# Will this change to a Trainium2 kernel pass its check?

The kernel runs 3 model parts in a row (whispe, codegen350, persimmon) on the 8 cores of one Trainium2 chip. It is written with Tile and Bass and kept as a source tree under src/, which a build step joins into one file. The check builds it, runs it in the instruction-level simulator with the race detector on, and compares the outputs with a reference. The source before the change passes.

## The change

~~~diff
--- a/src/codegen350/order.py
+++ b/src/codegen350/order.py
@@ -15,7 +15,8 @@
     heads(K, 0)
     K.pool.wait_ge(*quadnorm.arrived(K, 4))
     before.deal(K, 2)
-    fuse.chunk(K, 2)
+    for k in (2, 3, 4):
+        fuse.chunk(K, k)
     heads(K, 1)
     before_out.send(K, 0)
     before_out.send(K, 1)
@@ -30,7 +31,7 @@
     ffn.gelu(K, 1, 1)
     K.act.preload_act_table_set("exp_and_others")
     K.pe.wait_ge(S.ve, 2)
-    scores.maxima_row(K, HEADS, 3, 1)
+    scores.maxima_row(K, HEADS, 3, 1, on_dve=True)
     ffn.hidden(K, 1, 0, 0)
     qkv.wait_heads(K)
     softmax.piece(K, HEADS, 3, 1, 0)
@@ -56,13 +57,12 @@
     softmax.piece(K, HEADS, 4, 0, 0)
     softmax.piece(K, HEADS, 4, 0, 1)
     before_out.add(K, 2)
-    for k in (3, 4):
-        fuse.chunk(K, k)
     K.pool.wait_ge(S.r_p[3][1], exchange.HERE)
     before_out.send(K, 2)
     softmax.values(K, HEADS, 4, 0, 0)
     softmax.values(K, HEADS, 4, 0, 1)
     ffn.mixed(K, 0)
+    fuse.chunk(K, 5)
     ffn.hidden(K, 0, 0, 0)
     ffn.hidden(K, 0, 0, 1)
     out.add(K, 1)
@@ -77,7 +77,7 @@
     quadnorm.turn(K, 5, 2)
     for T in range(2):
         ffn.down(K, 0, 1, T)
-    for k in (5, 6, 7):
+    for k in (6, 7):
         fuse.chunk(K, k)
     K.pool.wait_ge(*quadnorm.arrived(K, 5))
     for n in range(2):
--- a/src/common/scores.py
+++ b/src/common/scores.py
@@ -31,7 +31,7 @@
     K.dve.wait_ge(S.sc, u - 3)
     i = 2 * h + T
     K.dve.tensor_reduce(out=m.mcol[:, r % 2, i : i + 1], in_=out[:, 0 : A.keys], axis=AX.X, op=ALU.max, negate=True).then_inc(S.mx, 1)
-def maxima_row(K, A, r, b, bank=None):
+def maxima_row(K, A, r, b, bank=None, on_dve=False):
     S, m, n = K.sem, K.mem, A.piece0[r]
     out = m.bank(4 + n % 2 if bank is None else bank).bitcast(BF)[64:65, 0:512]
     K.pe.wait_ge(S.mx, 4 * r + 4)
@@ -40,6 +40,7 @@
     for i in range(4):
         ins = K.pe.transpose(out[:, 128 * i : 128 * i + 128], m.mcol[:, r % 2, i : i + 1], m.ident[:])
     ins.then_inc(S.mr, 1)
-    K.act.wait_ge(S.mr, r + 1)
-    K.act.copy(out=m.qa[64:65, :, block(b)], in_=out.rearrange("o (h q) -> o h q", h=2)).then_inc(S.mq, 1)
+    eng = K.dve if on_dve else K.act
+    eng.wait_ge(S.mr, r + 1)
+    (K.dve.tensor_copy if on_dve else K.act.copy)(out=m.qa[64:65, :, block(b)], in_=out.rearrange("o (h q) -> o h q", h=2)).then_inc(S.mq, 1)
 
--- a/src/persimmon/loads.py
+++ b/src/persimmon/loads.py
@@ -1,7 +1,8 @@
 from src.common.kit import row
 from src.common.stream import gated
 from src.persimmon.config import DOWN
-BEHIND = {4: "r_p11", 8: "r_h3", 11: "r_h4", 25: "r_p31", 28: "r_h5"}
+BACKGROUND = 13
+BEHIND = {13: "r_h4", 28: "r_h5"}
 def loads(K):
     S, m, w = K.sem, K.mem, lambda n: K.ins["persimmon_" + n]
     wu = w("w_up").rearrange("(f j p u) n -> p (f j) u n", f=2, j=4, u=2)
--- a/src/persimmon/order.py
+++ b/src/persimmon/order.py
@@ -4,8 +4,9 @@
 from src.persimmon import ffn, fuse, out
 def layer(K):
     fuse.bias_rows(K)
+    consts.warm(K, 20, 2)
     fuse.bias_sum(K)
-    consts.warm(K, 24, 0)
+    consts.warm(K, 8, 2)
     for m in range(8):
         ffn.up(K, m)
         if m % 2:
--- a/src/schedule.py
+++ b/src/schedule.py
@@ -23,7 +23,9 @@
     stream.stream(K, first.load("wo2"), whispe_weights[2:])
     stream.stream(K, first.load("xq0"), first_loads.own_tokens(K))
     stream.stream(K, second.load("wq"), second_loads.loads(K))
-    stream.stream(K, third.load("wu0"), third_loads.loads(K))
+    last_weights, at = third_loads.loads(K), third_loads.BACKGROUND
+    stream.stream(K, third.load("wu0"), last_weights[:at], depth=2)
+    stream.stream(K, third.load("wu0") + at, last_weights[at:])
     K.sp.wait_ge(*quadnorm.arrived(K, 5))
     landed_rows(K, K.sp, (0, 1), K.sem.got0)
 def finish(K):
--- a/src/whispe/order.py
+++ b/src/whispe/order.py
@@ -91,9 +91,12 @@
     for step, *what in steps:
         step(*what)
 def blocks(K):
+    K.pe.wait_ge(K.sem.tq4, 2)
+    consts.warm(K, 10, 0)
     oproj.turn(K, 1)
+    consts.warm(K, 5, 0)
     oproj.project(K, 1)
-    K.pe.wait_ge(K.sem.tq4, 2)
+    consts.warm(K, 14, 0)
     for m in range(4):
         ffn.up(K, 0, m)
         if m == 0:
@@ -117,10 +120,10 @@
             fuse.chunk(K, m // 2)
     tables.widen(K)
     ffn.down_first(K, 1)
+    pieces(K, 1)
+    deal(K, 1)
     out.add(K, 0)
     next_norm.read(K, 0)
-    pieces(K, 1)
-    deal(K, 1)
     quadnorm.combine(K, 3)
     next_norm.finish(K, 0)
     fuse.columns(K)
~~~

## Review

The diff moves fuse.chunk calls in src/codegen350/order.py ahead of other work and moves one maxima_row copy from the activation engine to the vector engine. The diff has four hunks in that file. What stands before and after the moved chunks and the maxima_row call?

~~~text
$ cat -n src/codegen350/order.py | sed -n '1,80p'
1	from src.codegen350 import ffn, out, qkv
2	from src.codegen350.config import HEADS
3	from src.common import exchange, quadnorm, scores, softmax
4	from src.persimmon import fuse
5	from src.persimmon import norm as next_norm
6	from src.whispe import order as before
7	from src.whispe import out as before_out
8	def layer(K):
9	    S = K.sem
10	    ffn.up(K, 0, 0)
11	    ffn.gelu(K, 0, 0)
12	    quadnorm.turn(K, 4, 1)
13	    ffn.up(K, 0, 1)
14	    ffn.gelu(K, 0, 1)
15	    heads(K, 0)
16	    K.pool.wait_ge(*quadnorm.arrived(K, 4))
17	    before.deal(K, 2)
18	    fuse.chunk(K, 2)
19	    heads(K, 1)
20	    before_out.send(K, 0)
21	    before_out.send(K, 1)
22	    ffn.up(K, 1, 0)
23	    ffn.gelu(K, 1, 0)
24	    K.pe.wait_ge(S.rr, 4)
25	    K.pe.wait_ge(S.ev, 6)
26	    K.pe.wait_ge(S.hs, 5)
27	    scores.score_half(K, HEADS, 3, 1, 0, banks=(5, 6))
28	    scores.score_half(K, HEADS, 3, 1, 1, after=12)
29	    ffn.up(K, 1, 1)
30	    ffn.gelu(K, 1, 1)
31	    K.act.preload_act_table_set("exp_and_others")
32	    K.pe.wait_ge(S.ve, 2)
33	    scores.maxima_row(K, HEADS, 3, 1)
34	    ffn.hidden(K, 1, 0, 0)
35	    qkv.wait_heads(K)
36	    softmax.piece(K, HEADS, 3, 1, 0)
37	    softmax.piece(K, HEADS, 3, 1, 1)
38	    ffn.hidden(K, 1, 1, 0)
39	    softmax.values(K, HEADS, 3, 1, 0)
40	    softmax.piece(K, HEADS, 3, 1, 2)
41	    ffn.hidden(K, 1, 0, 1)
42	    softmax.values(K, HEADS, 3, 1, 1)
43	    softmax.piece(K, HEADS, 3, 1, 3)
44	    ffn.hidden(K, 1, 1, 1)
45	    softmax.values(K, HEADS, 3, 1, 2)
46	    softmax.values(K, HEADS, 3, 1, 3)
47	    ffn.mixed(K, 1)
48	    scores.score_half(K, HEADS, 4, 0, 0, banks=(5, 6))
49	    ffn.turn_mix(K, 1)
50	    scores.score_half(K, HEADS, 4, 0, 1, banks=(5, 6))
51	    for n in range(2):
52	        for T in range(2):
53	            ffn.down(K, 1, n, T)
54	        ffn.deal(K, 1, n)
55	    scores.maxima_row(K, HEADS, 4, 0)
56	    softmax.piece(K, HEADS, 4, 0, 0)
57	    softmax.piece(K, HEADS, 4, 0, 1)
58	    before_out.add(K, 2)
59	    for k in (3, 4):
60	        fuse.chunk(K, k)
61	    K.pool.wait_ge(S.r_p[3][1], exchange.HERE)
62	    before_out.send(K, 2)
63	    softmax.values(K, HEADS, 4, 0, 0)
64	    softmax.values(K, HEADS, 4, 0, 1)
65	    ffn.mixed(K, 0)
66	    ffn.hidden(K, 0, 0, 0)
67	    ffn.hidden(K, 0, 0, 1)
68	    out.add(K, 1)
69	    next_norm.read(K)
70	    ffn.turn_mix(K, 0)
71	    ffn.hidden(K, 0, 1, 0)
72	    quadnorm.combine(K, 5)
73	    next_norm.finish(K)
74	    ffn.hidden(K, 0, 1, 1)
75	    ffn.down(K, 0, 0, 0)
76	    ffn.down(K, 0, 0, 1)
77	    quadnorm.turn(K, 5, 2)
78	    for T in range(2):
79	        ffn.down(K, 0, 1, T)
80	    for k in (5, 6, 7):
~~~

Lines 18, 33, 59 and 80 of src/codegen350/order.py show the fuse chunks that move and the row copy ahead of softmax.piece. The moved calls come from src/persimmon/fuse.py, imported at line 4. Which engine runs fuse.chunk, which tiles and loads does it read, and what does it count or wait on?

~~~text
$ cat -n src/persimmon/fuse.py | sed -n '1,80p'
1	from src.common.kit import ACT, ALU
2	from src.common.stream import landed
3	from src.persimmon.config import load
4	GAIN, BIAS, UP = 8, 16, 4
5	def chunk(K, c):
6	    S, m = K.sem, K.mem
7	    j, u = divmod(c, 2)
8	    K.act.wait_ge(*landed(K, load(f"wu{8 + c}")))
9	    if c >= 2:
10	        K.act.wait_ge(S.fu, c - 1)
11	    tmp = m.tmp3[:, c % 2, :]
12	    K.act.activation(out=tmp, in_=m.wu3[:, 8 + c, :], func=ACT.Copy, scale=m.colb[:, u, GAIN + 4 + j : GAIN + 5 + j]).then_inc(S.fa, 1)
13	    K.dve.wait_ge(*landed(K, load(f"wu{c}")))
14	    if c == 0:
15	        K.dve.wait_ge(S.zp, 3)
16	    K.dve.wait_ge(S.fa, c + 1)
17	    g0 = m.colb[:, u, GAIN + j : GAIN + j + 1]
18	    K.dve.scalar_tensor_tensor(out=m.w3[:, c, :], in0=m.wu3[:, c, :], scalar=g0, in1=tmp, op0=ALU.mult, op1=ALU.add).then_inc(S.fu, 1)
19	def columns(K):
20	    m = K.mem
21	    src = m.colb[:, 0:2, BIAS : BIAS + 8].rearrange("p u r -> p r u").unsqueeze(3).broadcast_to([128, 8, 2, 32])
22	    K.dve.tensor_copy(out=m.bcol[:].rearrange("p (r u) x -> p r u x", u=2), in_=src).then_inc(K.sem.bc, 1)
23	def bias_rows(K):
24	    S, m = K.sem, K.mem
25	    K.pe.wait_ge(S.bc, 1)
26	    K.pe.wait_ge(S.mq, 5)
27	    K.pe.wait_ge(S.ge, 20)
28	    for n in range(2):
29	        for s in range(4):
30	            for g in range(4):
31	                c = 4 * s + g
32	                if n == 0:
33	                    K.pe.wait_ge(*landed(K, load(f"wu{c}")))
34	                ins = K.pe.matmul(
35	                    m.bank(n)[32 * g : 32 * g + 32], lhsT=m.bcol[:, c, :], rhs=m.wu3[:, c, 512 * n : 512 * n + 512], start=s == 0, stop=s == 3
36	                )
37	        ins.then_inc(S.br, 1)
38	    for n in range(2):
39	        K.act.wait_ge(S.br, n + 1)
40	        K.act.copy(out=m.brow[:, 512 * n : 512 * n + 512], in_=m.bank(n)).then_inc(S.be, 1)
41	def bias_sum(K):
42	    S, m, out = K.sem, K.mem, K.mem.bank(7)[:, 0:8]
43	    K.pe.wait_ge(S.be, 2)
44	    for t in range(8):
45	        ins = K.pe.matmul(out[:, t : t + 1], lhsT=m.brow[:, 128 * t : 128 * t + 128], rhs=m.ones[:, 0:1], start=True, stop=True)
46	    ins.then_inc(S.bs, 1)
47	    K.dve.wait_ge(S.bs, 1)
48	    up = m.colb[:, 2:4, UP : UP + 4].rearrange("p v r -> p r v")
49	    K.dve.scalar_tensor_tensor(
50	        out=m.bup3[:].rearrange("p (r v) -> p r v", v=2), in0=out.rearrange("p (r v) -> p r v", v=2), scalar=1.0 / 32, in1=up, op0=ALU.mult, op1=ALU.add
51	    ).then_inc(S.bu, 1)
~~~

Lines 8 to 18 of src/persimmon/fuse.py answer the question: the activation engine scales wu3 into tmp3 and the vector engine writes w3, each waiting on landed loads. Chunks 3 to 5 thus need w3 space and wu loads earlier. The diff also removes gates in src/persimmon/loads.py. In which order are the tiles loaded there, and which entries carry a gate?

~~~text
$ cat -n src/persimmon/loads.py | sed -n '1,60p'
1	from src.common.kit import row
2	from src.common.stream import gated
3	from src.persimmon.config import DOWN
4	BEHIND = {4: "r_p11", 8: "r_h3", 11: "r_h4", 25: "r_p31", 28: "r_h5"}
5	def loads(K):
6	    S, m, w = K.sem, K.mem, lambda n: K.ins["persimmon_" + n]
7	    wu = w("w_up").rearrange("(f j p u) n -> p (f j) u n", f=2, j=4, u=2)
8	    wd = w("w_down").rearrange("(k p) n -> p k n", p=128)
9	    out = [
10	        *[(m.wu3[:, c], wu[:, c // 2, c % 2]) for low in range(8) for c in (low, low + 8)],
11	        *[
12	            (m.wd3[:, k, cols], wd[:, k, cols], (S.fu, 8) if k < 2 else (S.q, 9) if k < 6 else (S.zp, 3))
13	            for k in DOWN for cols in (slice(0, 1024), slice(1024, 2048))
14	        ],
15	        (m.bd3[:], row(w("b_down")), (S.dn, 12)),
16	    ]
17	    return gated(K, out, BEHIND)
~~~

Lines 10 to 16 of src/persimmon/loads.py show wu tiles in pairs (low, low plus 8), then wd3 and bd3, with only some entries carrying a wait; BEHIND names semaphores for some entries. wu3, w3, tmp3 and mcol may now share bytes with live tiles. Where are wu3, w3, tmp3, r_p11 and r_h3 placed or used in src?

~~~text
$ grep -rnE 'wu3|\bw3\b|tmp3|r_p11|r_h3|def stream|def gated|def landed|S\.mq\b|sem\.mq\b|tq4|def warm|depth' src
src/common/outputs.py:2:def landed_rows(K, eng, folds, got):
src/common/arena.py:17:A2, _ = lay(BASE, ("tmp3", [128, 2, 1024], BF), ("wide", [128, 2, 4, 128], BF))
src/common/arena.py:22:    ("w3", [128, 8, 1024], BF),
src/common/arena.py:31:D, END_D = lay(END_C, ("wu3", [128, 16, 1024], BF))
src/common/stream.py:3:def stream(K, first, loads, depth=RING):
src/common/stream.py:10:        if k >= depth and depth < RING:
src/common/stream.py:11:            K.sp.wait_ge(ring[(k - depth) % RING], 16 * ((k - depth) // RING + 1))
src/common/stream.py:13:def gated(K, loads, behind):
src/common/stream.py:17:def landed(K, k):
src/common/consts.py:38:def warm(K, n, bank):
src/common/vectors.py:36:        K.act.copy(out=m.tableq[:, a : a + 2, :], in_=m.bank(a, 2).rearrange("p (a c) -> p a c", a=2)[:, :, 0:256]).then_inc(S.tq4, 1)
src/common/scores.py:44:    K.act.copy(out=m.qa[64:65, :, block(b)], in_=out.rearrange("o (h q) -> o h q", h=2)).then_inc(S.mq, 1)
src/common/sems.py:10:    small col colv tab tp4 tq4
src/common/sems.py:19:    r_h0 r_h1 r_h2 r_h3 r_h4 r_h5
src/common/sems.py:20:    r_p00 r_p01 r_p10 r_p11 r_p20 r_p21 r_p30 r_p31 r_p40 r_p41
src/common/softmax.py:7:        K.pe.wait_ge(S.mq, r + 1)
src/whispe/order.py:96:    K.pe.wait_ge(K.sem.tq4, 2)
src/whispe/oproj.py:16:        K.pe.wait_ge(S.mq, 2)
src/whispe/oproj.py:47:    quadnorm.finish(K, b, m.z[:, b, :], m.tableq[:, 0, :], m.tableq[:, 1, :], tables=(K.sem.tq4, 2))
src/persimmon/fuse.py:11:    tmp = m.tmp3[:, c % 2, :]
src/persimmon/fuse.py:12:    K.act.activation(out=tmp, in_=m.wu3[:, 8 + c, :], func=ACT.Copy, scale=m.colb[:, u, GAIN + 4 + j : GAIN + 5 + j]).then_inc(S.fa, 1)
src/persimmon/fuse.py:18:    K.dve.scalar_tensor_tensor(out=m.w3[:, c, :], in0=m.wu3[:, c, :], scalar=g0, in1=tmp, op0=ALU.mult, op1=ALU.add).then_inc(S.fu, 1)
src/persimmon/fuse.py:26:    K.pe.wait_ge(S.mq, 5)
src/persimmon/fuse.py:35:                    m.bank(n)[32 * g : 32 * g + 32], lhsT=m.bcol[:, c, :], rhs=m.wu3[:, c, 512 * n : 512 * n + 512], start=s == 0, stop=s == 3
src/persimmon/ffn.py:13:    ffn.up(K, TILE0 + m, m, K.mem.w3, CHUNKS, lambda c: quadnorm.gathered(K, 2, c))
src/persimmon/loads.py:4:BEHIND = {4: "r_p11", 8: "r_h3", 11: "r_h4", 25: "r_p31", 28: "r_h5"}
src/persimmon/loads.py:10:        *[(m.wu3[:, c], wu[:, c // 2, c % 2]) for low in range(8) for c in (low, low + 8)],
src/persimmon/out.py:33:def landed_on(K, eng, n):
src/codegen350/config.py:7:LOADS = "wq wk wv wo wu0 wu1 wu2 wu3 wd0 wd1 wd2 wd3".split()
~~~

The grep places tmp3, w3 and wu3 at src/common/arena.py lines 17, 22 and 31, and shows a depth wait at src/common/stream.py line 11, under the condition of line 10. Chunks 3 to 5 write w3 and tmp3 earlier, and loads fill wu3 with fewer gates. Which other tiles are laid at the same offsets as w3, tmp3 and wu3?

~~~text
$ cat -n src/common/arena.py | sed -n '1,70p'
1	from math import prod
2	from concourse import mybir
3	from src.common.kit import BF, F32
4	BASE, TOP = 16512, 229344
5	def lay(at, *rows):
6	    plan = {}
7	    for name, shape, dtype in rows:
8	        plan[name] = (shape, dtype, at)
9	        at += (prod(shape[1:]) * (4 if dtype == F32 else 2) + 31) // 32 * 32
10	    return plan, at
11	A, END_A = lay(
12	    BASE,
13	    ("x", [128, 6, 1024], BF), ("h1", [128, 8, 768], BF),
14	    ("wq1", [128, 8, 128], BF), ("wk1", [128, 8, 128], BF), ("wv1", [128, 8, 128], BF),
15	    ("bv1", [1, 128], BF), ("bo1", [1, 1024], BF),
16	)
17	A2, _ = lay(BASE, ("tmp3", [128, 2, 1024], BF), ("wide", [128, 2, 4, 128], BF))
18	A3, END_A3 = lay(BASE, ("wd3", [128, 8, 2048], BF))
19	B, END_B = lay(END_A, ("wo1", [128, 8, 1024], BF), ("wu1", [128, 8, 512], BF), ("wd1", [128, 4, 1024], BF))
20	B2, END_B2 = lay(
21	    END_A,
22	    ("w3", [128, 8, 1024], BF),
23	    ("turn_q", [128, 2, 256], BF), ("turn_1", [128, 2, 256], F32), ("turn_2", [128, 2, 256], F32), ("turn_v", [128, 256], BF),
24	    ("relu3", [128, 4, 256], F32), ("bd3", [1, 2048], BF), ("brow", [128, 1024], BF),
25	)
26	C, END_C = lay(
27	    END_B,
28	    ("wq2", [128, 8, 128], BF), ("wk2", [128, 8, 128], BF), ("wv2", [128, 8, 128], BF),
29	    ("wo2", [128, 1024], BF), ("wu2", [128, 8, 512], BF), ("wd2", [128, 4, 1024], BF),
30	)
31	D, END_D = lay(END_C, ("wu3", [128, 16, 1024], BF))
32	E, END_E = lay(
33	    END_D,
34	    ("ident", [128, 128], BF), ("ones", [128, 128], BF), ("sel", [128, 2, 32], BF),
35	    ("quad", [128, 4, 32], F32), ("mask_qk", [128, 128], BF), ("mask_kq", [128, 128], BF),
36	    ("swap", [128, 128], BF), ("s16", [128, 16], F32), ("s32", [128, 32], F32), ("half", [128, 1], F32),
37	    ("veca", [9, 256], BF), ("vecb", [24, 256], BF), ("cola", [128, 4, 9], F32), ("colb", [128, 4, 24], F32),
38	    ("bd12", [33, 1024], BF),
39	    ("vecq", [128, 256], BF), ("spread", [128, 128], BF), ("tableq", [128, 4, 256], BF),
40	    ("cos", [128, 512], BF), ("sin", [128, 512], BF), ("rcos", [128, 4, 16], BF), ("rsin", [128, 4, 16], BF),
41	    ("stat1", [128, 6, 2, 6], F32), ("mv1", [128, 6, 2], F32), ("rstd1", [128, 6], F32),
42	    ("qn", [128, 768], BF), ("kn", [128, 768], BF), ("qa", [128, 2, 768], BF), ("ka", [128, 2, 768], BF), ("v", [128, 6, 2, 65], BF),
43	    ("mcol", [128, 2, 4], BF), ("mpart", [128, 2, 2], BF), ("pT", [128, 4, 2, 256], BF), ("rsum", [128, 4], F32),
44	    ("mix", [128, 5, 2, 128], BF), ("mixT", [128, 2, 256], BF), ("mixg", [32, 3, 8, 128], BF), ("mixgT", [128, 2, 8, 32], BF), ("xq", [128, 3, 256], BF), ("z", [128, 3, 256], F32),
45	    ("stat", [128, 6, 6], F32), ("mv", [128, 6, 2], F32), ("var", [128, 6], F32), ("rstd", [128, 6], F32),
46	    ("cent", [128, 2, 256], F32), ("hq", [128, 2, 256], BF), ("hT", [128, 6, 256], BF),
47	    ("every", [128, 3, 8, 256], BF), ("hid", [128, 2, 4, 256], BF), ("part", [128, 2, 2, 1024], BF), ("pe", [128, 3, 2, 1024], BF),
48	    ("y", [128, 5, 256], BF), ("y3", [128, 4, 128], BF),
49	)
50	E1, _ = lay(E["mixg"][2], ("bcol", [128, 16, 32], BF), ("bup3", [128, 8], F32))
51	PRELUDE = ("s16", "s32")
52	assert A3["wd3"][2] + 6 * 4096 <= A["wq1"][2]
53	assert END_A3 <= END_A and END_B2 <= END_B and END_E <= TOP, (END_A3 - END_A, END_B2 - END_B, END_E - TOP)
54	class Arena:
55	    def __init__(self, nc, stack):
56	        stack.enter_context(nc.sbuf_tensor("arena", [128, TOP - BASE], mybir.dt.uint8))
57	        self.psum = stack.enter_context(nc.psum_tensor("banks", [128, 8 * 512], F32))
58	        self.placed = []
59	        for plan in (A, A2, A3, B, B2, C, D, E, E1):
60	            for name, (shape, dtype, at) in plan.items():
61	                t = nc.alloc_sbuf_tensor_at(name, shape, dtype, offset=at)
62	                setattr(self, name, t)
63	                if name not in PRELUDE:
64	                    self.placed.append(t)
65	    def bank(self, i, n=1):
66	        return self.psum[:, 512 * i : 512 * (i + n)]
~~~

Arena lines 17 to 31 lay w3 over wo1, tmp3 over x, and wu3 with no overlap; the zp wait of chunk 0 stands ahead of later w3 writes. Open hazards: warm in banks 0 and 2 against unread results, mq from two engines, load counts under depth 2. The diff's warm is at src/common/consts.py line 38. What does it write, and does it wait?

~~~text
$ cat -n src/common/consts.py | sed -n '30,48p'
30	        nc.gpsimd.tensor_copy(out=m.spread[rows][0:4].rearrange("p (j t) -> p j t", j=4), in_=unit)
31	def first_vectors(K):
32	    nc, m, w = K.nc, K.mem, lambda n: K.ins["whispe_" + n]
33	    for at, n in ((0, "g_a"), (4, "b_a")):
34	        nc.scalar.dma_start(out=m.veca[at : at + 4, :], in_=w(n).rearrange("(j c) -> j c", j=4))
35	    nc.scalar.dma_start(out=m.veca[8:9, 0:128], in_=row(w("b_q")))
36	    nc.scalar.dma_start(out=m.veca[8:9, 128:256], in_=row(w("b_k")))
37	    nc.scalar.dma_start(out=m.bv1[:], in_=row(w("b_v")))
38	def warm(K, n, bank):
39	    for _ in range(n):
40	        K.pe.matmul(K.mem.bank(bank)[:, 0:128], lhsT=K.mem.ident[:], rhs=K.mem.ident[:], start=True, stop=True)
~~~

Lines 23 to 37 of src/persimmon/fuse.py show bias_rows waiting for bc, mq and ge 20 before it writes banks 0 and 1; the diff puts warm in bank 2 after it. Steps ffn.down of src/codegen350/order.py precede it. The import of src.common by that file suggests a shared ffn file. Which banks does it use, and who reads them?

~~~text
$ cat -n src/common/ffn.py | sed -n '1,60p'
1	from src.common.exchange import deal_rows
2	from src.common.kit import ACT, halves_first
3	def slot_of(K, t):
4	    return K.mem.bank(t % 4 // 2)[:, 256 * (t % 2) : 256 * (t % 2) + 256]
5	def bank_of(K, d):
6	    return K.mem.bank(d - 14 if d in (14, 15) else 2 + d % 4)
7	def up(K, t, m, weight, chunks, rhs):
8	    S = K.sem
9	    if t >= 4 and t % 2 == 0:
10	        K.pe.wait_ge(S.ge, t - 2)
11	    for c in range(chunks):
12	        ins = K.pe.matmul(slot_of(K, t), lhsT=weight[:, c, 128 * m : 128 * m + 128], rhs=rhs(c), start=c == 0, stop=c == chunks - 1)
13	    ins.then_inc(S.up, 1)
14	def gelu(K, t, bias, hid):
15	    K.act.wait_ge(K.sem.up, t + 2 - t % 2)
16	    K.act.activation(out=halves_first(hid), in_=slot_of(K, t), func=ACT.Gelu_apprx_tanh, bias=bias).then_inc(K.sem.ge, 1)
17	def down(K, i, n, T, terms, start=True, stop=True):
18	    S, d = K.sem, 4 * i + 2 * n + T
19	    e = d // 2
20	    if e >= 2 and start:
21	        K.pe.wait_ge((S.ea, S.ev)[T], e - 1)
22	    for k, (l, r) in enumerate(terms):
23	        ins = K.pe.matmul(
24	            bank_of(K, d), lhsT=l[:, 128 * T : 128 * T + 128], rhs=r[:, 512 * n : 512 * n + 512],
25	            start=start and k == 0, stop=stop and k == len(terms) - 1,
26	        )
27	    if stop:
28	        ins.then_inc(S.dn, 1)
29	def keep(K, i, n, T, dst, sent=()):
30	    S, d = K.sem, 4 * i + 2 * n + T
31	    eng = (K.act, K.dve)[T]
32	    for gate in sent:
33	        eng.wait_ge(*gate)
34	    eng.wait_ge(S.dn, d + 1)
35	    (K.act.copy if T == 0 else K.dve.tensor_copy)(out=dst, in_=bank_of(K, d)).then_inc((S.ea, S.ev)[T], 1)
36	def deal(K, i, n, dst, src, arrival, sent):
37	    S, e = K.sem, 2 * i + n
38	    K.pool.wait_ge(S.ea, e + 1)
39	    K.pool.wait_ge(S.ev, e + 1)
40	    deal_rows(K, dst, src, arrival, sent)
~~~

Warm writes its bank with no wait at all (src/common/consts.py 38 to 40). Lines 5 to 6 of src/common/ffn.py put d=12 in bank 2 and d=14 and 15 in banks 0 and 1; keep reads each. Open: is bank 2's reader awaited before warm in bank 2? What do the lines from 74 of src/codegen350/order.py, after the last down and turn, wait for?

~~~text
$ cat -n src/codegen350/order.py | sed -n '74,120p'
74	    ffn.hidden(K, 0, 1, 1)
75	    ffn.down(K, 0, 0, 0)
76	    ffn.down(K, 0, 0, 1)
77	    quadnorm.turn(K, 5, 2)
78	    for T in range(2):
79	        ffn.down(K, 0, 1, T)
80	    for k in (5, 6, 7):
81	        fuse.chunk(K, k)
82	    K.pool.wait_ge(*quadnorm.arrived(K, 5))
83	    for n in range(2):
84	        ffn.deal(K, 0, n)
85	    out.send(K, 1)
86	def heads(K, b):
87	    for x in qkv.ORDER:
88	        qkv.project(K, b, x)
89	        qkv.take(K, b, x)
90	    qkv.rotate(K, b, 0)
91	    qkv.turn_values(K, b)
92	    qkv.rotate(K, b, 1)
93	    qkv.split(K, b)
~~~

Lines 75 to 79 of src/codegen350/order.py put quadnorm.turn(K, 5, 2) between the downs, and the rest waits nothing on the tensor engine; persimmon bias_rows follows. If argument 2 is a bank, that transpose lies where the new warm writes, and its reader matters. Does turn use that argument as a bank, and who waits on its result?

~~~text
$ grep -rnE 'def (turn|finish|combine|gathered|arrived|down|deal|keep)\(|S\.(ea|ev|tr|tn|dn|ht|th|hs)\b|quadnorm\.turn|bank\([^in]|consts\.warm' src
src/schedule.py:29:def finish(K):
src/common/arena.py:65:    def bank(self, i, n=1):
src/common/consts.py:40:        K.pe.matmul(K.mem.bank(bank)[:, 0:128], lhsT=K.mem.ident[:], rhs=K.mem.ident[:], start=True, stop=True)
src/common/vectors.py:17:    out = K.mem.bank(7).bitcast(BF)
src/common/vectors.py:25:    def keep():
src/common/vectors.py:33:        K.pe.matmul(m.bank(a)[:, 0:256], lhsT=m.spread[rows_of(a)][0:4], rhs=m.vecq[rows_of(a)][0:4], start=True, stop=True).then_inc(S.tp4, 1)
src/common/vectors.py:36:        K.act.copy(out=m.tableq[:, a : a + 2, :], in_=m.bank(a, 2).rearrange("p (a c) -> p a c", a=2)[:, :, 0:256]).then_inc(S.tq4, 1)
src/common/fold.py:4:    S, m, out = K.sem, K.mem, K.mem.bank(6)[:, 0:256]
src/common/fold.py:7:        K.pe.wait_ge(S.hs, f + 3 if f < 3 else f + 2)
src/common/fold.py:19:    K.dve.tensor_tensor(out=m.y[:, f, :], in0=m.bank(6)[:, 0:256], in1=residual, op=ALU.add).then_inc(S.yq, 1)
src/common/quadnorm.py:4:def chain_bank(K, q):
src/common/quadnorm.py:5:    return K.mem.bank(7 if q in (0, 2) else 6)
src/common/quadnorm.py:13:def combine(K, q):
src/common/quadnorm.py:16:    K.pe.matmul(chain_bank(K, q)[:, 256:258], lhsT=m.quad[:].rearrange("k j t -> k (j t)"), rhs=m.mv[:, q, :], start=True, stop=True).then_inc(S.cmo, 1)
src/common/quadnorm.py:17:def finish(K, q, src, gain=None, bias=None, tables=None):
src/common/quadnorm.py:19:    mom = chain_bank(K, q)[:, 256:258]
src/common/quadnorm.py:39:def turn(K, q, slot):
src/common/quadnorm.py:41:    out = chain_bank(K, q).bitcast(BF)[:, 640:896]
src/common/quadnorm.py:47:    K.act.copy(out=m.hT[:, q, :], in_=out).then_inc(S.hs, 1)
src/common/quadnorm.py:48:    K.pool.wait_ge(S.hs, q + 1)
src/common/quadnorm.py:50:def gathered(K, slot, c):
src/common/quadnorm.py:54:def arrived(K, q):
src/common/ffn.py:4:    return K.mem.bank(t % 4 // 2)[:, 256 * (t % 2) : 256 * (t % 2) + 256]
src/common/ffn.py:6:    return K.mem.bank(d - 14 if d in (14, 15) else 2 + d % 4)
src/common/ffn.py:17:def down(K, i, n, T, terms, start=True, stop=True):
src/common/ffn.py:21:        K.pe.wait_ge((S.ea, S.ev)[T], e - 1)
src/common/ffn.py:28:        ins.then_inc(S.dn, 1)
src/common/ffn.py:29:def keep(K, i, n, T, dst, sent=()):
src/common/ffn.py:34:    eng.wait_ge(S.dn, d + 1)
src/common/ffn.py:35:    (K.act.copy if T == 0 else K.dve.tensor_copy)(out=dst, in_=bank_of(K, d)).then_inc((S.ea, S.ev)[T], 1)
src/common/ffn.py:36:def deal(K, i, n, dst, src, arrival, sent):
src/common/ffn.py:38:    K.pool.wait_ge(S.ea, e + 1)
src/common/ffn.py:39:    K.pool.wait_ge(S.ev, e + 1)
src/common/scores.py:6:    out = [m.bank(banks[h], 2 if A.keys > 512 else 1) for h in range(2)]
src/common/scores.py:26:    q0, out = 256 * b + 128 * T, m.bank(A.score_banks[h], 2)
src/common/scores.py:36:    out = m.bank(4 + n % 2 if bank is None else bank).bitcast(BF)[64:65, 0:512]
src/common/softmax.py:5:    bank = m.bank(4 + n % 2)
src/common/softmax.py:24:    bank = m.bank(A.mix_bank)
src/common/softmax.py:41:    rows = m.bank(A.mix_bank)[:, 0:260].rearrange("q (g c) -> q g c", g=4)
src/whispe/norm_in.py:23:    return K.mem.bank(2 * (b % 2), 2).bitcast(BF).rearrange("p (c t) -> p c t", c=8)
(90 lines in all)
~~~

The grep shows turn 5 writing bank 6 (src/common/quadnorm.py 4 to 5 and 41), so its argument 2 is no bank. Bank 2 still receives downs with d%4 equal to 0 below 14 or above 15. Which index i do the calls of ffn.down and keep in src/codegen350/ffn.py pass, and what does the file wait for?

~~~text
$ grep -rnE 'def |ffn\.|wait|ROWS|TILE|return|import' src/codegen350/ffn.py
1:from src.codegen350.config import CHUNKS, HEADS, ROUND, load
2:from src.common import ffn, quadnorm
3:from src.common.softmax import mix
4:from src.common.kit import BF, halves_first
5:from src.common.stream import landed
7:def up(K, b, pair, tiles=(0, 1)):
9:        K.pe.wait_ge(*quadnorm.arrived(K, 3))
11:            K.pe.wait_ge(*landed(K, load(f"wu{j}")))
13:        ffn.up(K, NUMBER[b, pair] + e, 2 * pair + e, K.mem.wu2, CHUNKS, lambda c: quadnorm.gathered(K, b, c))
14:def gelu(K, b, pair):
15:    K.act.wait_ge(K.sem.dn, 12)
18:        ffn.gelu(K, NUMBER[b, pair] + e, K.mem.colb[:, 2 + e, 2 + pair : 3 + pair], K.mem.hid[:, b, m, :])
19:def turn_mix(K, b):
22:    K.pe.wait_ge(S.mix, r + 1)
26:    K.act.wait_ge(S.mt, r + 1)
28:def mixed(K, b):
30:def terms(K, b):
31:    return [(K.mem.hid[:, b, k, :], K.mem.wd2[:, k, :]) for k in range(4)], [(K.mem.mixT[:, b, :], K.mem.wo2)]
32:def hidden(K, b, n, pair):
36:            K.pe.wait_ge(*landed(K, load(name)))
38:        K.pe.wait_ge(K.sem.ge, 20)
40:        K.pe.wait_ge(K.sem.ex, 24)
41:    K.pe.wait_ge(K.sem.ge, NUMBER[b, pair] + 2)
43:        ffn.down(K, i, n, T, rows[2 * pair : 2 * pair + 2], start=pair == 0, stop=False)
44:def down(K, b, n, T):
47:        K.pe.wait_ge(S.mg, i + 1)
48:    ffn.down(K, i, n, T, terms(K, b)[1], start=False)
50:    ffn.keep(K, i, n, T, mem.part[:, b, T, 512 * n : 512 * n + 512], sent)
51:def deal(K, b, n):
53:    ffn.deal(K, i, n, mem.pe[:, b, :, half], mem.part[:, b, :, half], S.r_p[i][n], (S.sent_p0, S.sent_p1)[b])
~~~

The grep of src/codegen350/ffn.py shows keep at line 50 in down but not the value of i for block 0. With i=4, d=16 would lie in bank 2, read by the activation engine. Lines 19 to 50 must decide: is i 4 for block 0, and does the tensor engine wait on that keep in hidden, down or turn_mix?

~~~text
$ cat -n src/codegen350/ffn.py | sed -n '19,54p'
19	def turn_mix(K, b):
20	    S, m, r = K.sem, K.mem, ROUND[b]
21	    out = m.bank(HEADS.mix_bank).bitcast(BF)[:, 640:896]
22	    K.pe.wait_ge(S.mix, r + 1)
23	    for T in range(2):
24	        ins = K.pe.transpose(out[:, 128 * T : 128 * T + 128], m.mix[:, r, T, :], m.ident[:])
25	    ins.then_inc(S.mt, 1)
26	    K.act.wait_ge(S.mt, r + 1)
27	    K.act.copy(out=halves_first(m.mixT[:, b, :]), in_=out.rearrange("q (s T p) -> q s T p", s=8, T=2)).then_inc(S.mg, 1)
28	def mixed(K, b):
29	    mix(K, HEADS, ROUND[b], b)
30	def terms(K, b):
31	    return [(K.mem.hid[:, b, k, :], K.mem.wd2[:, k, :]) for k in range(4)], [(K.mem.mixT[:, b, :], K.mem.wo2)]
32	def hidden(K, b, n, pair):
33	    i, rows = ROUND[b], terms(K, b)[0]
34	    if (i, n, pair) == (3, 0, 0):
35	        for name in ("wo", "wd0", "wd1", "wd2", "wd3"):
36	            K.pe.wait_ge(*landed(K, load(name)))
37	    if (i, n, pair) == (3, 1, 0):
38	        K.pe.wait_ge(K.sem.ge, 20)
39	    if (i, n, pair) == (4, 1, 0):
40	        K.pe.wait_ge(K.sem.ex, 24)
41	    K.pe.wait_ge(K.sem.ge, NUMBER[b, pair] + 2)
42	    for T in range(2):
43	        ffn.down(K, i, n, T, rows[2 * pair : 2 * pair + 2], start=pair == 0, stop=False)
44	def down(K, b, n, T):
45	    S, mem, i = K.sem, K.mem, ROUND[b]
46	    if (n, T) == (0, 0):
47	        K.pe.wait_ge(S.mg, i + 1)
48	    ffn.down(K, i, n, T, terms(K, b)[1], start=False)
49	    sent = [((S.sent_p0, 64), (S.sent_p1, 32))[b]] if n == 0 else []
50	    ffn.keep(K, i, n, T, mem.part[:, b, T, 512 * n : 512 * n + 512], sent)
51	def deal(K, b, n):
52	    S, mem, i, half = K.sem, K.mem, ROUND[b], slice(512 * n, 512 * n + 512)
53	    ffn.deal(K, i, n, mem.pe[:, b, :, half], mem.part[:, b, :, half], S.r_p[i][n], (S.sent_p0, S.sent_p1)[b])
~~~

Lines 33, 34 and 39 take i from ROUND[b] and test it for 3 and 4, so block 0 is likely i=4; down then gives d=16, bank 2, and the activation engine's keep ends with ea 9. No wait for ea 9 appears in lines 32 to 50. quadnorm.turn(K, 5, 2) stands between that keep and bias_rows. What does the tensor engine await in turn, and could it cover the keep?

~~~text
$ cat -n src/common/quadnorm.py | sed -n '1,58p'
1	from src.common.exchange import HERE, gather
2	from src.common.kit import ALU, BF, EPS
3	DV0 = 12
4	def chain_bank(K, q):
5	    return K.mem.bank(7 if q in (0, 2) else 6)
6	def read(K, q, src):
7	    S, st, mv = K.sem, K.mem.stat[:, q, :], K.mem.mv[:, q, :]
8	    K.dve.bn_stats(out=st, in_=src).then_inc(S.dv, 1)
9	    K.dve.wait_ge(S.dv, DV0 + 4 * q + 1)
10	    K.dve.bn_aggr(out=mv, in_=st).then_inc(S.dv, 1)
11	    K.dve.wait_ge(S.dv, DV0 + 4 * q + 2)
12	    K.dve.scalar_tensor_tensor(out=mv[:, 1:2], in0=mv[:, 0:1], scalar=mv[:, 0:1], in1=mv[:, 1:2], op0=ALU.mult, op1=ALU.add).then_inc(S.cmb, 1)
13	def combine(K, q):
14	    S, m = K.sem, K.mem
15	    K.pe.wait_ge(S.cmb, q + 1)
16	    K.pe.matmul(chain_bank(K, q)[:, 256:258], lhsT=m.quad[:].rearrange("k j t -> k (j t)"), rhs=m.mv[:, q, :], start=True, stop=True).then_inc(S.cmo, 1)
17	def finish(K, q, src, gain=None, bias=None, tables=None):
18	    S, m = K.sem, K.mem
19	    mom = chain_bank(K, q)[:, 256:258]
20	    cent, out, var, rstd = m.cent[:, q % 2, :], m.hq[:, q % 2, :], m.var[:, q : q + 1], m.rstd[:, q : q + 1]
21	    K.dve.wait_ge(S.cmo, q + 1)
22	    K.dve.tensor_scalar(out=var, in0=mom[:, 0:1], scalar1=mom[:, 0:1], scalar2=mom[:, 1:2], op0=ALU.mult, op1=ALU.subtract).then_inc(S.dv, 1)
23	    K.dve.wait_ge(S.dv, DV0 + 4 * q + 3)
24	    K.dve.tensor_scalar(out=var, in0=var, scalar1=-1.0, scalar2=EPS, op0=ALU.mult, op1=ALU.add).then_inc(S.vr, 1)
25	    K.pool.wait_ge(S.vr, q + 1)
26	    K.pool.tensor_tensor(out=rstd, in0=var, in1=m.half[:], op=ALU.pow).then_inc(S.pw, 1)
27	    if gain is not None:
28	        if tables:
29	            K.dve.wait_ge(*tables)
30	        K.dve.scalar_tensor_tensor(out=cent, in0=src, scalar=mom[:, 0:1], in1=gain, op0=ALU.subtract, op1=ALU.mult).then_inc(S.dv, 1)
31	        K.dve.wait_ge(S.dv, DV0 + 4 * q + 4)
32	    K.dve.wait_ge(S.pw, q + 1)
33	    if q >= 2:
34	        K.dve.wait_ge(S.tq, q - 1)
35	    if gain is not None:
36	        K.dve.scalar_tensor_tensor(out=out, in0=cent, scalar=rstd, in1=bias, op0=ALU.mult, op1=ALU.add).then_inc(S.hq, 1)
37	    else:
38	        K.dve.tensor_scalar(out=out, in0=src, scalar1=mom[:, 0:1], scalar2=rstd, op0=ALU.subtract, op1=ALU.mult).then_inc(S.hq, 1)
39	def turn(K, q, slot):
40	    S, m = K.sem, K.mem
41	    out = chain_bank(K, q).bitcast(BF)[:, 640:896]
42	    K.pe.wait_ge(S.hq, q + 1)
43	    for u in range(2):
44	        t = K.pe.transpose(out[:, 128 * u : 128 * u + 128], m.hq[:, q % 2, u:256:2], m.ident[:])
45	    t.then_inc(S.tq, 1)
46	    K.act.wait_ge(S.tq, q + 1)
47	    K.act.copy(out=m.hT[:, q, :], in_=out).then_inc(S.hs, 1)
48	    K.pool.wait_ge(S.hs, q + 1)
49	    gather(K, m.every[:, slot], m.hT[:, q, :], S.r_h[q])
50	def gathered(K, slot, c):
51	    j, u = divmod(c, 2)
52	    at = 32 * (4 * u + j)
53	    return K.mem.every[:, slot, :, at : at + 32]
54	def arrived(K, q):
55	    return K.sem.r_h[q], HERE
~~~

src/common/quadnorm.py line 42 answers: turn awaits hq 6, and next_norm.finish (order line 73) precedes the keep of d=16, so hq 6 does not order that keep. The bank 2 hazard stays open on every tensor engine wait read. The fuse and mq hazards were weighed less; stream.py and whispe's oproj were not opened. Does the check report a race?

## Verdict

1. The change puts consts.warm(K, 20, 2) between bias_rows and bias_sum. consts.py 38-40 writes columns 0 to 127 of bank 2 with no wait.
2. codegen350/order.py 75 runs down for block 0, half 0, T=0. codegen350/ffn.py 33-40 take i from ROUND[b]; if i=4, d = 4*4 + 0 + 0 = 16, and common/ffn.py 6 gives bank 2 + 16%4 = 2. Lines 30-35: the activation engine's keep reads that bank and brings ea to 9, likely, counting e = 16/2 = 8 from zero.
3. After it the tensor engine waits for hq 6 in turn (quadnorm.py 42), which the vector engine produces from finish at order line 73, ahead of the keep. The half 1 downs have start=False and do not wait for ea. bias_rows waits for bc 1, mq 5, ge 20 and landed wu loads (fuse.py 25-33). None follows the keep in the lines read.
4. Before, warm stood in bank 0 after bias_sum, whose be 2 wait (fuse.py 43) follows activation copies queued behind the keep. The second new warm still has that cover.
5. w3 lies over wo1, but chunk 0 waits for zp 3 ahead of later chunks (fuse.py 14-15). wu3 shares no bytes (arena.py 31).
6. Open: stream depth and ring counts, whispe's bank 0 warms, the mq order, and the moved pieces; weighed lower.
7. The bank 2 overwrite is unordered with the keep's read: a data race.

Forecast: data race.

## The check

~~~text
tile_stack_whispe_codegen350_persimmon.py: 40 modules, 1502 lines
E   concourse.bass_interp.WorkerRaceCondition: Worker process crashed during simulation: 1 (exit code 1), 2 (exit code 1), 3 (exit code 1), 4 (exit code 1), 5 (exit code 1), 6 (exit code 1), 7 (exit code 1), 8 (exit code 1)
E   Worker 1 raised bass_rust.PsumBankConflict: PSUM bank conflict (core 0): PE WRITE(banks) and the earlier Activation READ(banks) both use PSUM bank 2, partitions 0-31, and nothing orders them: the earlier instruction is Activation instruction #114 and engine PE is only synchronized with Activation instructions through #113. Two engines may not access one 2048-byte PSUM bank within the same 32-partition quadrant at the same time, reads included and whether or not their bytes overlap (here partitions 0-127 on Activation and 0-127 on PE): the bank is one single-ported RAM per partition and the hardware does not arbitrate. On trn2 the NEFF runs to completion and NRT reports TRAINIUM_NC_ERROR_TYPE_PSUM_COLLISION (NRT_EXEC_COMPLETED_WITH_ERR, code 1004), a colliding read can return corrupted data and a colliding Activation or DVE write is mostly dropped; measured for every pairing of a PE write, an Activation read or write and a DVE read or write in one block, clean across quadrants and across banks. Order the two with a semaphore wait, or put them on different banks. (neuron-cc's sched
E   Prior Instruction I-3404 : ACT TensorCopy wait:S[dn]>=17 out=[dt.bfloat16@timed_kernel/part_171_set:[[4096, 128], [1, 512]]] in=[dt.float32@banks_set+1024:[[4096, 128], [1, 512]]]  update:S[ea]++1 layer=timed_kernel
E   Current Instruction I-3867 :  PE Matmult out=[dt.float32@banks_set+1024:[[4096, 128], [1, 128]]] in=[dt.bfloat16@timed_kernel/ident_122_set:[[128, 128], [1, 128]], dt.bfloat16@timed_kernel/ident_122_set:[[128, 128], [1, 128]]] start_tensor_calc=True stop_tensor_calc=True tile_size=(128, 128) tile_position=(0, 0)  layer=timed_kernel
E   Prior READ AP: PhysicalAccessPattern(ap=[[4096, 128], [1, 512]], offset=1024, dtype=dt.float32, dynamic_ap_info=None, memref='banks', memsetref='banks_set', shape_register=None, bass_ap=None)
E   Current WRITE AP: PhysicalAccessPattern(ap=[[4096, 128], [1, 128]], offset=1024, dtype=dt.float32, dynamic_ap_info=None, memref='banks', memsetref='banks_set', shape_register=None, bass_ap=None)
E   Prior Instruction Traceback:
E     File "test_sim_stack_whispe_codegen350_persimmon.py", line 1161, in test_tile_stack_whispe_codegen350_persimmon
E       _rtest()
E     File "test_sim_stack_whispe_codegen350_persimmon.py", line 867, in test_tile_stack_whispe_codegen350_persimmon
E       _ret = tile_stack_whispe_codegen350_persimmon_kernel(tc, ins, outs)
E     File "src/main.py:24, in tile_stack_whispe_codegen350_persimmon_kernel
E       schedule__layers(K)
E     File "src/schedule.py:51, in schedule__layers
E       codegen350_order__layer(K)
E     File "src/codegen350/order.py:75, in codegen350_order__layer
E       codegen350_ffn__down(K, 0, 0, 0)
E     File "src/codegen350/ffn.py:50, in codegen350_ffn__down
E       common_ffn__keep(K, i, n, T, mem.part[:, b, T, 512 * n : 512 * n + 512], sent)
E     File "src/common/ffn.py:35, in common_ffn__keep
E       (K.act.copy if T == 0 else K.dve.tensor_copy)(out=dst, in_=common_ffn__bank_of(K, d)).then_inc((S.ea, S.ev)[T], 1)
E   Current Instruction Traceback:
E     File "test_sim_stack_whispe_codegen350_persimmon.py", line 1161, in test_tile_stack_whispe_codegen350_persimmon
E       _rtest()
E     File "test_sim_stack_whispe_codegen350_persimmon.py", line 867, in test_tile_stack_whispe_codegen350_persimmon
E       _ret = tile_stack_whispe_codegen350_persimmon_kernel(tc, ins, outs)
E     File "src/main.py:24, in tile_stack_whispe_codegen350_persimmon_kernel
E       schedule__layers(K)
E     File "src/schedule.py:52, in schedule__layers
E       persimmon_order__layer(K)
E     File "src/persimmon/order.py:7, in persimmon_order__layer
E       common_consts__warm(K, 20, 2)
E     File "src/common/consts.py:40, in common_consts__warm
E       K.pe.matmul(K.mem.bank(bank)[:, 0:128], lhsT=K.mem.ident[:], rhs=K.mem.ident[:], start=True, stop=True)
E   (The other workers' errors are in this exception's `raised`, and on stderr.)
1 failed
~~~

## Finding the cause

The check names the activation copy waiting for dn 17, the keep of d=16 in bank 2, against warm(K, 20, 2) at src/persimmon/order.py line 7, with nothing ordering them. A wait for that copy's ea count would order them. Who increments or waits on ea over src, and does anything else count on it?

~~~text
$ grep -rnE '\bea\b' src
src/common/ffn.py:21:        K.pe.wait_ge((S.ea, S.ev)[T], e - 1)
src/common/ffn.py:35:    (K.act.copy if T == 0 else K.dve.tensor_copy)(out=dst, in_=bank_of(K, d)).then_inc((S.ea, S.ev)[T], 1)
src/common/ffn.py:38:    K.pool.wait_ge(S.ea, e + 1)
src/common/sems.py:8:    up ge dn ea ev
src/persimmon/ffn.py:52:        K.pool.wait_ge(S.ea, 2 * BLOCK + n + 1)
src/codegen350/qkv.py:13:    before = {(0, V): (S.ea, 6), (0, Q): (S.ea, 5), (0, KEYS): (S.ev, 5), (1, V): (S.ve, 1), (1, Q): (S.r1, 1), (1, KEYS): (S.r1, 2)}
~~~

ea grows at one place, src/common/ffn.py line 35, by the activation copies; its tensor engine waits printed are line 21 there and likely src/codegen350/qkv.py line 13. The patch belongs around line 7 of src/persimmon/order.py. What stands between bias_rows and both warms in the changed file, and what follows?

~~~text
$ cat -n src/persimmon/order.py | sed -n '1,30p'
1	from src.codegen350 import out as before_out
2	from src.common import consts
3	from src.common.outputs import landed_rows
4	from src.persimmon import ffn, fuse, out
5	def layer(K):
6	    fuse.bias_rows(K)
7	    consts.warm(K, 20, 2)
8	    fuse.bias_sum(K)
9	    consts.warm(K, 8, 2)
10	    for m in range(8):
11	        ffn.up(K, m)
12	        if m % 2:
13	            ffn.relu(K, m - 1)
14	            ffn.relu(K, m)
15	        if m == 6:
16	            before_out.add(K, 0)
17	            before_out.send(K, 0)
18	    landed_rows(K, K.pool, (2,), K.sem.got0b)
19	    landed_rows(K, K.pool, (3, 4), K.sem.got1)
20	    for n in range(4):
21	        for T in range(2):
22	            ffn.down_first(K, n, T)
23	            if n >= 2 and T:
24	                out.add(K, n - 2)
25	                out.send(K, n - 2)
26	            if n == 3 and T:
27	                out.landed_on(K, K.dve, 0)
28	            ffn.down(K, n, T)
29	    for n in (2, 3):
30	        out.add(K, n)
~~~

src/persimmon/ffn.py line 52 waits for ea at 2 * BLOCK + n + 1, so persimmon's own keeps likely continue the same count. The count for the new wait depends on keeps ahead of d=16. What does src/persimmon/ffn.py add to ea?

~~~text
$ cat -n src/persimmon/ffn.py | sed -n '1,56p'
1	from src.common import ffn, quadnorm
2	from src.common.exchange import HERE, deal_rows
3	from src.common.kit import ACT, ALU, halves_first
4	from src.common.stream import landed
5	from src.persimmon.config import BLOCK, CHUNKS, DOWN, TILE0, load
6	def hid(K):
7	    return K.mem.hid[:].rearrange("p b m t -> p (b m) t")
8	SLOTS = 3
9	def up(K, m):
10	    if m == 0:
11	        K.pe.wait_ge(K.sem.fu, CHUNKS)
12	        K.pe.wait_ge(*quadnorm.arrived(K, 5))
13	    ffn.up(K, TILE0 + m, m, K.mem.w3, CHUNKS, lambda c: quadnorm.gathered(K, 2, c))
14	def relu(K, m):
15	    S, mem, t = K.sem, K.mem, TILE0 + m
16	    K.act.wait_ge(S.up, t + 2 - t % 2)
17	    if m == 0:
18	        K.act.wait_ge(S.bu, 1)
19	    if m >= 4:
20	        K.act.wait_ge(S.sq, m - 3)
21	    r = mem.relu3[:, m % 4, :]
22	    K.act.activation(out=r, in_=ffn.slot_of(K, t), func=ACT.Relu, bias=mem.bup3[:, m : m + 1]).then_inc(S.ge, 1)
23	    K.dve.wait_ge(S.ge, t + 1)
24	    if m == 0:
25	        K.dve.wait_ge(S.dn, 20)
26	    split = r.rearrange("q (s T p) -> q s T p", T=2, s=8)
27	    K.dve.tensor_tensor(out=halves_first(hid(K)[:, m, :]), in0=split, in1=split, op=ALU.mult).then_inc(S.sq, 1)
28	def down_first(K, n, T):
29	    if (n, T) == (0, 0):
30	        K.pe.wait_ge(K.sem.sq, 6)
31	        for k in DOWN[:4]:
32	            for half in range(2):
33	                K.pe.wait_ge(*landed(K, load(f"wd{k}{half}")))
34	    ffn.down(K, BLOCK, n, T, terms(K)[:4], stop=False)
35	def terms(K):
36	    return [(hid(K)[:, k, :], K.mem.wd3[:, k, :]) for k in DOWN]
37	def down(K, n, T):
38	    S, mem = K.sem, K.mem
39	    if (n, T) == (0, 0):
40	        K.pe.wait_ge(S.sq, 8)
41	        for k in DOWN[4:]:
42	            for half in range(2):
43	                K.pe.wait_ge(*landed(K, load(f"wd{k}{half}")))
44	    ffn.down(K, BLOCK, n, T, terms(K)[4:], start=False)
45	    part = mem.part[:].rearrange("p T a c -> p T (a c)")
46	    sent = [(S.sent_p0, 96), (S.sent_p1, 64)] if n == 0 else []
47	    cols = slice(512 * n, 512 * n + 512)
48	    ffn.keep(K, BLOCK, n, T, part[:, T, cols], sent)
49	    if T == 1:
50	        if n >= SLOTS:
51	            K.pool.wait_ge(S.r_c[n - SLOTS], HERE)
52	        K.pool.wait_ge(S.ea, 2 * BLOCK + n + 1)
53	        K.pool.wait_ge(S.ev, 2 * BLOCK + n + 1)
54	        deal_rows(K, landing(K, n), part[:, :, cols], S.r_l[n], S.sent)
55	def landing(K, n):
56	    return K.mem.pe[:, 1:3].rearrange("q s T c -> q (s T c)").rearrange("q (n T c) -> q n T c", n=4, T=2)[:, n % SLOTS]
~~~

The message concerns bank 2, but the change also puts three warms in bank 0 of src/whispe/order.py around oproj.turn and oproj.project, left open before. Does src/whispe/oproj.py use bank 0?

~~~text
$ cat -n src/whispe/oproj.py | sed -n '1,50p'
1	from src.common import quadnorm
2	from src.common.softmax import mix
3	from src.common.exchange import HERE, deal_tokens
4	from src.common.kit import ALU, BF, quarter, rows_of
5	from src.common.stream import landed
6	from src.whispe.config import HEADS, load
7	def deal_mix(K, b):
8	    S, m = K.sem, K.mem
9	    mix(K, HEADS, b, b)
10	    K.pool.wait_ge(S.mix, b + 1)
11	    deal_tokens(K, m.mixg[:, b], m.mix[:, b], S.r_mix[b])
12	def turn(K, b):
13	    S, m = K.sem, K.mem
14	    out = quadnorm.chain_bank(K, b).bitcast(BF)[:, 640:896]
15	    if b == 0:
16	        K.pe.wait_ge(S.mq, 2)
17	    elif b == 1:
18	        K.pe.wait_ge(S.mix, 3)
19	    else:
20	        K.pe.wait_ge(S.hs, 1)
21	    K.pe.wait_ge(S.r_mix[b], HERE)
22	    for s in range(8):
23	        ins = K.pe.transpose(out[:, 32 * s : 32 * s + 32], m.mixg[:, b, s, :], m.ident[0:32, 0:32])
24	    ins.then_inc(S.mt, 1)
25	    K.dve.wait_ge(S.mt, b + 1)
26	    K.dve.tensor_copy(out=m.mixgT[:, b % 2], in_=out.rearrange("p (s t) -> p s t", s=8)).then_inc(S.mg, 1)
27	def project(K, b):
28	    S, m, out = K.sem, K.mem, quadnorm.chain_bank(K, b)[:, 0:256]
29	    if b == 0:
30	        for j in range(4):
31	            K.dve.wait_ge(*landed(K, load(f"xq{j}")))
32	    K.pe.wait_ge(S.mg, b + 1)
33	    for j in range(4):
34	        K.pe.matmul(out[rows_of(j)], lhsT=m.ones[0:1, 0:32], rhs=m.bo1[0:1, quarter(j)], start=True, stop=False)
35	    for s in range(8):
36	        if b == 0 and s % 2 == 0:
37	            K.pe.wait_ge(*landed(K, load(f"wo{s // 2}")))
38	        for j in range(4):
39	            ins = K.pe.matmul(out[rows_of(j)], lhsT=m.mixgT[:, b % 2, s, :], rhs=m.wo1[:, s, quarter(j)], start=False, stop=s == 7)
40	    ins.then_inc(S.zp, 1)
41	    K.dve.wait_ge(S.zp, b + 1)
42	    K.dve.tensor_tensor(out=m.z[:, b, :], in0=out, in1=m.xq[:, b, :], op=ALU.add).then_inc(S.zc, 1)
43	    K.dve.wait_ge(S.zc, b + 1)
44	    quadnorm.read(K, b, m.z[:, b, :])
45	def finish(K, b):
46	    m = K.mem
47	    quadnorm.finish(K, b, m.z[:, b, :], m.tableq[:, 0, :], m.tableq[:, 1, :], tables=(K.sem.tq4, 2))
~~~

The whispe lines use banks 6 and 7, so the oproj steps do not touch bank 0; other bank 0 readers stay unread there. src/persimmon/order.py has no wait of its own between bias_rows and warm, and persimmon's keeps come later on ea. Does a wait for ea 9 ahead of line 7 cure the conflict?

The message sets the tensor engine's matmul of src/persimmon/order.py line 7, warm(K, 20, 2), against the activation copy of src/common/ffn.py line 35, which waits for dn 17 and updates ea. That copy is the keep of src/codegen350/order.py line 75: i=4, n=0, T=0, so d=16, bank 2 + 16%4 = 2, e = 16/2 = 8, and ea e+1 = 9, the count that src/common/ffn.py line 38 also uses. The tensor engine last waits for ea 8 in down line 21, for e = 9, at half 1; bias_rows adds no ea wait. The added warm therefore may write bank 2 during that read. The old warm ran after bias_sum, whose be 2 wait follows later activation copies. The second warm keeps that cover.

~~~diff
--- a/src/persimmon/order.py
+++ b/src/persimmon/order.py
@@ -4,6 +4,7 @@
 from src.persimmon import ffn, fuse, out
 def layer(K):
     fuse.bias_rows(K)
+    K.pe.wait_ge(K.sem.ea, 9)
     consts.warm(K, 20, 2)
     fuse.bias_sum(K)
     consts.warm(K, 8, 2)
~~~

The bank 2 conflict should be gone, since the tensor engine waits for the ninth ea update, made only on the activation queue ahead of the bias copies. The check likely passes; a later hazard that the stopped run did not reach remains possible.

~~~text
tile_stack_whispe_codegen350_persimmon.py: 40 modules, 1503 lines
Relative error of output 0 in the simulator: 3.332e-03
Relative error of output 1 in the simulator: 4.742e-03
Relative error of output 2 in the simulator: 5.692e-03
1 passed
~~~

## Why

The change put consts.warm(K, 20, 2) between bias_rows and bias_sum in src/persimmon/order.py, where its matmuls write PSUM bank 2. The keep in src/common/ffn.py line 35 for d=16 reads bank 2 on the activation engine and then raises ea to 9. No tensor engine wait ahead of the warm covered that copy, and the check reported the pair as unordered (PsumBankConflict). Adding one tensor engine wait for ea 9 ahead of the warm, with the rest of the change kept, made the check pass. In these runs a persimmon warm failed with its bank's last activation copy unordered before it, and held where the tensor engine had waited for a count raised by that copy or by a later one on the same engine.

Read before the verdict: src/codegen350/order.py:1-80, src/persimmon/fuse.py:1-80, src/persimmon/loads.py:1-60, src/common/arena.py:1-70, src/common/consts.py:30-48, src/common/ffn.py:1-60, src/codegen350/order.py:74-120, src/codegen350/ffn.py:19-54, src/common/quadnorm.py:1-58.
